# Will this change to a Trainium2 kernel pass its check?

The kernel runs 3 model parts in a row (loftr, wavlm, wan) on the 8 cores of one Trainium2 chip. It is written with Tile and Bass and kept as a source tree under src/, which a build step joins into one file. The check builds it, runs it in the instruction-level simulator with the race detector on, and compares the outputs with a reference. The source before the change passes.

## The change

~~~diff
--- a/src/common/attend.py
+++ b/src/common/attend.py
@@ -1,13 +1,14 @@
 from concourse import mybir
 from src.common import softmax
 BF16 = mybir.dt.bfloat16
-def weights(h, k, *, score, banks, p, pT, neg, total, turn_banks):
+def weights(h, k, *, score, banks, p, pT, neg, total, turn_banks, fill):
     nc, pe, act, dve = h.nc, h.pe, h.act, h.dve
     scored = []
     for b, bank in enumerate(banks):
         for i in range(2):
             ins = score(2 * b + i, bank[:, i * 256 : (i + 1) * 256])
         scored.append(pe.up(ins))
+    fill(3)
     done = {}
     exps = {}
     def maxima(b):
@@ -29,6 +30,8 @@
         view = bank[:, 0:384].bitcast(BF16)
         for i in range(3):
             pair = part * 3 + i
+            if pair in (2, 4):
+                fill(1)
             pe.wait(dve, ready[pair // 2])
             for rt in range(2):
                 at = (i * 2 + rt) * 128
--- a/src/schedule.py
+++ b/src/schedule.py
@@ -82,19 +82,18 @@
     wavlm.feed_forward(h, k, w)
     x.scatter(*((flat(w[f"w_parts{c}"]), flat(w[f"w_part{c}"])) for c in range(2)))
     y0.send(x, l["l_ynat"], w["w_parts1"][:, :, :, :])
-    wan.modulation(h, k, n, 1)
-    x.gather((n["n_modg1"][:, :].rearrange("p (r c) -> p r c", r=8), n["n_msend1"][:, :]))
     wan.rope_tables(h, k, n)
-    wan.keep_warm(h, k, 14)
-    with s.block(h, "stream_cq1", gate=w["w_parts1"]):
-        wan_loads.square(s, n, ins, "cq", range(1, 2))
+    wan.keep_warm(h, k, 8)
+    with s.block(h, "stream_cq3", gate=w["w_parts1"]):
+        wan_loads.square(s, n, ins, "cq", range(3, 4))
     wavlm.finish(h, k, w)
     wan.input_norm(h, k, n, w)
     x.gather((flat(n["n_ng"]), flat3(n["n_wn"])))
-    wan.spread_rest(h, n)
-    wan.keep_warm(h, k, 20)
-    with s.block(h, "stream_cq3", gate=n["n_ng"]):
-        wan_loads.square(s, n, ins, "cq", range(2, 4))
+    wan.modulation(h, k, n, 1)
+    x.gather((n["n_modg1"][:, :].rearrange("p (r c) -> p r c", r=8), n["n_msend1"][:, :]))
+    wan.keep_warm(h, k, 10)
+    with s.block(h, "stream_cq1", gate=n["n_ng"]):
+        wan_loads.square(s, n, ins, "cq", range(1, 3))
         wan_loads.square(s, n, ins, "o", range(0, 2))
     wan.queries_keys(h, k, n)
     x.gather((n["n_sg"][:, :], n["n_srow"][:, :]), pattern="R p f -> S (R p) f")
@@ -109,6 +108,7 @@
     wan.self_attention(h, k, n)
     x.scatter((flat(n["n_recv"]), flat(n["n_send"])))
     wan.keep_warm(h, k, 14)
+    wan.spread_rest(h, n)
     wan.zeros(h, n)
     wavlm.rows_out(h, k, w)
     with s.block(h, "stream_last", gate=n["n_recv"]):
--- a/src/wan/tokens.py
+++ b/src/wan/tokens.py
@@ -34,6 +34,7 @@
         h, banks=h.bank[2:4], w=quarters(t, "o"), x=mix, bias=t["n_bias"][:, 0, :], pick=k["pick64"],
         ready=[lambda: pe.wait(dve, mixB), lambda: None])
     pe.holds(*(t[f"n_wo{q}"] for q in range(4)), t["n_recv"], at=done[1])
+    filler(h, k, h.bank[5])(3)
     x2 = gated(h, t, banks=h.bank[2:4], done=done, gate=GATE1, base=lambda b: y, out="n_x2")
     counts = []
     for b in range(2):
@@ -56,6 +57,7 @@
             kk = 6 * b + i
             ins = nc.tensor.matmul(total, lhsT=k["ones"][:, :], rhs=t["n_sq"][:, kk, :], start=kk == 0, stop=kk == KT - 1)
     act.wait(pe, pe.up(ins))
+    filler(h, k, h.bank[0])(4)
     scale = norms.rsqrt(h, t["n_rs"][:, :], total, 1.0 / D, EPS, factor=math.log(SCALE))
     dve.wait(act, scale)
     rs = t["n_rs"][:, :].unsqueeze(1).unsqueeze(1).to_broadcast([128, 3, 2, N])
@@ -75,7 +77,8 @@
             )
         return ins
     done = attend.weights(
-        h, k, score=score, banks=h.bank[0:3], p=t["n_p2"], pT=t["n_pT2"], neg=t["n_neg"], total=t["n_tot"], turn_banks=h.bank[3:5]
+        h, k, score=score, banks=h.bank[0:3], p=t["n_p2"], pT=t["n_pT2"], neg=t["n_neg"], total=t["n_tot"], turn_banks=h.bank[3:5],
+        fill=filler(h, k, h.bank[7]),
     )
     for part in range(2):
         bank = h.bank[part]
--- a/src/wavlm/attend.py
+++ b/src/wavlm/attend.py
@@ -1,5 +1,6 @@
 from concourse import mybir
 from src.common import attend
+from src.common.warm import filler
 from src.wavlm.config import N
 BF16 = mybir.dt.bfloat16
 def window_attention(h, k, t):
@@ -12,6 +13,7 @@
         )
     done = attend.weights(
         h, k, score=score, banks=h.bank[0:3], p=t["w_p"], pT=t["w_pT"], neg=t["w_neg"], total=t["w_sum"], turn_banks=h.bank[3:5],
+        fill=filler(h, k, h.bank[7]),
     )
     for part in range(2):
         bank = h.bank[part]
--- a/src/wavlm/layer.py
+++ b/src/wavlm/layer.py
@@ -24,7 +24,7 @@
 def attention(h, k, t):
     with h.section("wavlm_attend"):
         attend.window_attention(h, k, t)
-        h.pe.holds(*_names(t, "kg", "qbd", "pos", "p", "vn", "pT"), k["ident"], k["flip"], *h.bank[0:5])
+        h.pe.holds(*_names(t, "kg", "qbd", "pos", "p", "vn", "pT"), k["ident"], k["flip"], *h.bank[0:5], h.bank[7])
         h.act.holds(*_names(t, "p", "pT", "neg", "sum", "mixT"), *h.bank[0:5])
         h.dve.holds(*_names(t, "p", "pT", "neg", "sum", "mixT"), *h.bank[0:5])
 def close_attention(h, k, t, src, view):
~~~

## Review

The diff moves wan.modulation(h, k, n, 1), its gather and wan.spread_rest in src/schedule.py, and changes the order and the ranges of two load blocks. Starting from that hunk: in which order do the sections, gathers, scatters and stream blocks stand around it before the change, and which tiles gate the blocks?

~~~text
$ cat -n src/schedule.py | sed -n '58,137p'
58	    loftr.feed_forward(h, k, l)
59	    wavlm.project(h, s, k, w, l["l_y"], l["l_y"][:, :, 0:NA])
60	    window(x, w)
61	    loftr.rows_out(h, k, l)
62	    wan.keep_warm(h, k, 16)
63	    with s.block(h, "stream_raw", gate=w["w_vn"]):
64	        wavlm_loads.loads(s, w, ins, ("o",))
65	        wan_loads.mod_columns(h, s, n, ins, 0)
66	        wavlm_loads.ffn_loads(s, w, ins)
67	        wan_loads.slot_columns(h, s, n, ins)
68	    wavlm.attention(h, k, w)
69	    wavlm.vector_table(h, k, w)
70	    wan.cond(h, k, n)
71	    wan.modulation(h, k, n, 0)
72	    x.gather((n["n_modg0"][:, :].rearrange("p (r c) -> p r c", r=8), n["n_msend0"][:, :]))
73	    wavlm.close_attention(h, k, w, l["l_y"], l["l_y"][:, :, 0:NA])
74	    x.gather(*((flat(w[f"w_xg{c}"]), flat3(w[f"w_nb{c}"])) for c in range(2)))
75	    wan.spread(h, k, n)
76	    wan.fold(h, n, range(0, 6))
77	    wan.keep_warm(h, k, 14)
78	    with s.block(h, "stream_mod", gate=w["w_xg1"], small=[s.late]):
79	        wan_loads.late_small(h, s.late, nc.sync, n, ins)
80	        wan_loads.mod_columns(h, s, n, ins, 1)
81	        wan_loads.square(s, n, ins, "cq", range(0, 1))
82	    wavlm.feed_forward(h, k, w)
83	    x.scatter(*((flat(w[f"w_parts{c}"]), flat(w[f"w_part{c}"])) for c in range(2)))
84	    y0.send(x, l["l_ynat"], w["w_parts1"][:, :, :, :])
85	    wan.modulation(h, k, n, 1)
86	    x.gather((n["n_modg1"][:, :].rearrange("p (r c) -> p r c", r=8), n["n_msend1"][:, :]))
87	    wan.rope_tables(h, k, n)
88	    wan.keep_warm(h, k, 14)
89	    with s.block(h, "stream_cq1", gate=w["w_parts1"]):
90	        wan_loads.square(s, n, ins, "cq", range(1, 2))
91	    wavlm.finish(h, k, w)
92	    wan.input_norm(h, k, n, w)
93	    x.gather((flat(n["n_ng"]), flat3(n["n_wn"])))
94	    wan.spread_rest(h, n)
95	    wan.keep_warm(h, k, 20)
96	    with s.block(h, "stream_cq3", gate=n["n_ng"]):
97	        wan_loads.square(s, n, ins, "cq", range(2, 4))
98	        wan_loads.square(s, n, ins, "o", range(0, 2))
99	    wan.queries_keys(h, k, n)
100	    x.gather((n["n_sg"][:, :], n["n_srow"][:, :]), pattern="R p f -> S (R p) f")
101	    x.after(n["n_sg"][:, :])
102	    x.gather((n["n_kv2g"][:, :, :, :, :].rearrange("p r t a c -> p r (t a c)"), flat3(n["n_kvs2"][:, :, :, :].rearrange("p t a c -> p t (a c)"))),
103	             stream="quiet")
104	    wan.values_rope(h, k, n)
105	    wan.keep_warm(h, k, 6, bank=5)
106	    x.settle("quiet")
107	    with s.block(h, "stream_co", gate=n["n_sg"]):
108	        wan_loads.square(s, n, ins, "o", range(2, 4))
109	    wan.self_attention(h, k, n)
110	    x.scatter((flat(n["n_recv"]), flat(n["n_send"])))
111	    wan.keep_warm(h, k, 14)
112	    wan.zeros(h, n)
113	    wavlm.rows_out(h, k, w)
114	    with s.block(h, "stream_last", gate=n["n_recv"]):
115	        wan_loads.square(s, n, ins, "co", range(0, 4))
116	    wan.token_stages(h, k, n, w)
117	    with s.block(h, "stream_ffn"):
118	        wan_loads.feed_forward(s, n, ins)
119	    x.gather(*((flat(n[f"n_hg{c}"]), flat3(n[f"n_h3{c}"])) for c in range(4)))
120	    y1.send(x, w["w_ynat"], n["n_hg3"][:, :, :, :])
121	    gate = nc.sync.keepalive_nop([nc.sync.lower_ap(n["n_hg3"][:, :, :, :])])
122	    with tc.issue_after(gate.ins):
123	        y0.store(nc.sync, outs[0][0 : 8 * NA, :], 0, NA)
124	        y0.store(nc.sync, outs[0][8 * NA :, :], NA, NB)
125	        y1.store(nc.sync, outs[1][:, :])
126	    wan.keep_warm(h, k, 12)
127	    x.settle_all()
128	    wan.feed_forward(h, k, n)
129	    x.scatter(*((flat(n[f"n_parts{c}"]), flat(n[f"n_part{c}"])) for c in range(4)))
130	    wan.finish(h, k, n)
131	    yall = [n[f"n_yall{b}"] for b in range(2)]
132	    x.direct([y[:, :, :] for y in yall], lambda rank: [(y[:, rank, :], n[f"n_ynat{b}"][:, :]) for b, y in enumerate(yall)],
133	             lambda rank: [0], "root")
134	    x.settle_all()
135	    for b, y in enumerate(yall):
136	        dst = outs[2][:, b * 768 : b * 768 + 768].rearrange("(r p) f -> p r f", p=NA)
137	        (nc.sync, nc.scalar)[b].dma_start(out=dst, in_=y[:, :, :])
~~~

Line 94 has spread_rest before keep_warm and stream_cq3, and line 109 self_attention, after which the change puts it. From the moved names: where are spread_rest, spread, modulation, and the tiles n_modg1 and n_msend1 defined, placed, written and read?

~~~text
$ grep -rnE 'spread_rest|def (spread|modulation|zeros|keep_warm|filler|input_norm|fold|self_attention|queries_keys|values_rope)\b|n_modg|n_msend|n_rest|n_mod\b|n_mod1|n_vecs?\b|"msend|"modg|wcq|n_cq|filler' src
src/wan/tokens.py:4:from src.common.warm import filler
src/wan/tokens.py:49:    pe.holds(*(t[f"n_wcq{q}"] for q in range(4)), at=done[1])
src/wan/tokens.py:114:        out=t["n_n"][:, :, :], kt=KT, n=N, eps=EPS, fill=filler(h, k, h.bank[5]), gaps=(5, 8),
src/wan/layer.py:13:def modulation(h, k, t, part):
src/wan/layer.py:14:    with h.section(f"wan_mod{part}"):
src/wan/layer.py:17:        h.dve.holds(t[f"n_msend{part}"], k["vecs2"], h.bank[7])
src/wan/layer.py:18:def keep_warm(h, k, count, bank=7):
src/wan/layer.py:28:def spread(h, k, t):
src/wan/layer.py:32:        h.dve.holds(*_names(t, "mod0", "modg0", "mods", "bslot", "btmp"), k["vecs2"], k["percore"], h.bank[5])
src/wan/layer.py:33:def spread_rest(h, t):
src/wan/layer.py:34:    with h.section("wan_spread_rest"):
src/wan/layer.py:36:        h.dve.holds(*_names(t, "modg1", "mods"))
src/wan/layer.py:37:def fold(h, t, rows):
src/wan/layer.py:48:def input_norm(h, k, t, w):
src/wan/layer.py:54:def queries_keys(h, k, t):
src/wan/layer.py:60:def values_rope(h, k, t):
src/wan/layer.py:71:def self_attention(h, k, t):
src/wan/layer.py:78:def zeros(h, t):
src/wan/close.py:6:def input_norm(h, k, t, w, ready):
src/wan/plan.py:6:    *((f"n_wcq{q}", [128, 3, 1536], BF16, "W1", 36864 + 9216 * q) for q in range(4)),
src/wan/plan.py:23:    ("n_modg0", [128, 24], F32, "CK", 15456),
src/wan/plan.py:24:    ("n_modg1", [128, 48], F32, "CK", 15552),
src/wan/plan.py:30:    ("n_msend0", [128, 3], F32, "CK", 16160),
src/wan/plan.py:31:    ("n_msend1", [128, 6], F32, "CK", 16192),
src/wan/mod.py:25:    dve.up(nc.vector.tensor_tensor(t[f"n_msend{part}"][:, :], bank[:, 0:count], b, ALU.add))
src/wan/mod.py:26:def spread(h, t, part):
src/wan/mod.py:28:    g, m = t[f"n_modg{part}"], t["n_mods"]
src/wan/mod.py:56:def fold(h, t, rows):
src/wan/selfatt.py:4:from src.common.warm import filler
src/wan/selfatt.py:29:    fill = filler(h, k, h.bank[0])
src/wavlm/layer.py:19:def zeros(h, k, t):
src/wavlm/close.py:3:from src.common.warm import filler
src/wavlm/close.py:11:        out=t["w_c"][:, :, :], kt=KT, n=N, eps=EPS, fill=filler(h, k, h.bank[2]),
src/schedule.py:72:    x.gather((n["n_modg0"][:, :].rearrange("p (r c) -> p r c", r=8), n["n_msend0"][:, :]))
src/schedule.py:86:    x.gather((n["n_modg1"][:, :].rearrange("p (r c) -> p r c", r=8), n["n_msend1"][:, :]))
src/schedule.py:94:    wan.spread_rest(h, n)
src/common/warm.py:6:def filler(h, k, bank):
src/common/ffn.py:42:def fold(h, k, *, parts, bias, bank, first=0):
src/loftr/layer.py:2:from src.common.warm import filler, warm
src/loftr/layer.py:64:        mixed = attend.mix(h, k, t, filler(h, k, h.bank[1]))
(42 lines in all)
~~~

The grep placed modulation at src/wan/layer.py 13-17, spread_rest at 33-36, and n_modg1 and n_msend1 in buffer CK at 15552 and 16192. Going by these section definitions: which engines does each section hold which tiles and banks on, above all banks 0, 5 and 7 that the new fillers use?

~~~text
$ cat -n src/wan/layer.py | sed -n '1,80p'
1	from src.common import ffn
2	from src.common.lanes import GELU
3	from src.common.warm import warm
4	from src.wan import close, crosskv, mod, qkv, rope, selfatt, tokens
5	from src.wan.config import B_UP, KA, KB, KT, QA, QB, UP_ROWS, UP_TILES
6	def _names(t, *ns):
7	    return [t["n_" + n] for n in ns]
8	def cond(h, k, t):
9	    with h.section("wan_cond"):
10	        mod.silu(h, k, t)
11	        h.act.holds(t["n_mods"], k["vecs2"])
12	        h.dve.holds(*_names(t, "sc", "mods"), k["vecs2"])
13	def modulation(h, k, t, part):
14	    with h.section(f"wan_mod{part}"):
15	        mod.columns(h, k, t, h.bank[7], part)
16	        h.pe.holds(*_names(t, f"wmod{part}", "sc"), h.bank[7])
17	        h.dve.holds(t[f"n_msend{part}"], k["vecs2"], h.bank[7])
18	def keep_warm(h, k, count, bank=7):
19	    with h.section("warm"):
20	        warm(h, k, h.bank[bank], count)
21	        h.pe.holds(k["ident"], h.bank[bank])
22	def mem_columns(h, k, t):
23	    with h.section("wan_mem"):
24	        crosskv.turn_mem(h, k, t, h.bank[0:3])
25	        h.pe.holds(*_names(t, "mem", "memT"), k["ident"], *h.bank[0:3])
26	        h.act.holds(t["n_memT"], h.bank[1])
27	        h.dve.holds(t["n_memT"], h.bank[0], h.bank[2])
28	def spread(h, k, t):
29	    with h.section("wan_spread"):
30	        mod.slot_bias(h, k, t, h.bank[5], mod.spread(h, t, 0))
31	        h.pe.holds(*_names(t, "raw", "mod0"), h.bank[5])
32	        h.dve.holds(*_names(t, "mod0", "modg0", "mods", "bslot", "btmp"), k["vecs2"], k["percore"], h.bank[5])
33	def spread_rest(h, t):
34	    with h.section("wan_spread_rest"):
35	        mod.spread(h, t, 1)
36	        h.dve.holds(*_names(t, "modg1", "mods"))
37	def fold(h, t, rows):
38	    with h.section("wan_fold"):
39	        mod.fold(h, t, rows)
40	        h.act.holds(*_names(t, "raw", "mods", "junk32"))
41	        h.dve.holds(*_names(t, "raw", "mods", "wf", "junk32"))
42	def rope_tables(h, k, t):
43	    with h.section("wan_tables"):
44	        rope.tables(h, k, t, h.bank[4:6])
45	        h.pe.holds(t["n_dup"], k["ident"], *h.bank[4:6])
46	        h.act.holds(t["n_cs"], h.bank[5])
47	        h.dve.holds(*_names(t, "csn", "dup", "cs"), h.bank[4])
48	def input_norm(h, k, t, w):
49	    with h.section("wan_input"):
50	        close.input_norm(h, k, t, w, lambda i: None)
51	        h.pe.holds(w["w_y"], w["w_sq"], k["ones"], *h.bank[6:8])
52	        h.act.holds(w["w_c"], w["w_sq"], w["w_rs"], h.bank[7])
53	        h.dve.holds(w["w_y"], w["w_c"], w["w_rs"], t["n_wn"], *h.bank[6:8])
54	def queries_keys(h, k, t):
55	    with h.section("wan_qk"):
56	        qkv.project(h, k, t)
57	        h.pe.holds(*_names(t, "ng", "wf", "sqr"), k["cols"], *h.bank[0:6])
58	        h.act.holds(*_names(t, "sqr", "bslot"), *h.bank[0:6])
59	        h.dve.holds(*_names(t, "kq", "bslot"), k["vecs2"], *h.bank[0:6])
60	def values_rope(h, k, t):
61	    with h.section("wan_rope"):
62	        done = []
63	        for i, slot in enumerate((KA, KB, QA, QB)):
64	            done.append(rope.rotate(
65	                h, k, t, at=qkv.AT[slot], n=qkv.WIDTH[slot], bank=h.bank[i], buffer=i % 2, free=done[i - 2] if i > 1 else 0,
66	                table=512 if slot == QB else 0))
67	        qkv.values(h, t)
68	        h.pe.holds(*_names(t, "ng", "wf", "kq"), k["swap"], *h.bank[0:4], *h.bank[6:8])
69	        h.act.holds(t["n_v"], *h.bank[6:8])
70	        h.dve.holds(*_names(t, "v", "kq", "cs", "t1", "t2", "rot"), *h.bank[0:4], *h.bank[6:8])
71	def self_attention(h, k, t):
72	    with h.section("wan_selfatt"):
73	        keys, rq = selfatt.scales(h, k, t)
74	        selfatt.attention(h, k, t, keys, rq)
75	        h.pe.holds(*_names(t, "sg", "rot", "p", "v", "pT"), k["ones"], k["ident"], *h.bank)
76	        h.act.holds(*_names(t, "rk", "rq", "p", "neg", "tot", "pT", "send", "bslot"), *h.bank)
77	        h.dve.holds(*_names(t, "rk", "rq", "rot", "p", "neg", "tot", "pT", "send", "bslot"), k["percore"], *h.bank)
78	def zeros(h, t):
79	    with h.section("wan_zeros"):
80	        h.pool.up(h.nc.gpsimd.memset(t["n_q2p"][:, :, 1:3, :], 0.0))
~~~

Also named by the first grep, line 4 of src/wan/tokens.py imports filler, and the diff adds three fillers there on banks 5, 0 and 7. What do the new fill places follow and precede on the tensor engine, and which reads of those banks are still open there?

~~~text
$ cat -n src/wan/tokens.py | sed -n '1,80p'
1	import math
2	from concourse import mybir
3	from src.common import attend, matmul, norms
4	from src.common.warm import filler
5	from src.wan.crosskv import pieces
6	from src.wan.config import D, EPS, GATE1, KT, N, SCALE, SCALE2, SHIFT2
7	ALU, ACT = mybir.AluOpType, mybir.ActivationFunctionType
8	def tiles(bank, n=N):
9	    return bank[:, 0 : 6 * n].rearrange("p (k n) -> p k n", n=n)
10	def quarters(t, name):
11	    return lambda k: t[f"n_w{name}{k // 3}"][:, k % 3, :]
12	def gated(h, t, *, banks, done, gate, base, out, at=0):
13	    nc, dve = h.nc, h.dve
14	    counts = []
15	    for b, bank in enumerate(banks):
16	        cols = slice(at + 6 * b, at + 6 * b + 6)
17	        dve.wait(h.pe, done[b])
18	        dve.then(nc.vector.tensor_tensor(
19	            t[out][:, cols, :], tiles(bank), t["n_mods"][:, gate + 6 * b : gate + 6 * b + 6].unsqueeze(2).to_broadcast([128, 6, N]), ALU.mult))
20	        counts.append(dve.up(nc.vector.tensor_tensor(t[out][:, cols, :], t[out][:, cols, :], base(b), ALU.add)))
21	    return counts
22	def halves(wait, counts):
23	    return [lambda c=c: wait(c) for c in counts]
24	def output(h, k, t, y, meanwhile):
25	    nc, pe, act, dve = h.nc, h.pe, h.act, h.dve
26	    recv = t["n_recv"]
27	    pairs = recv[:, :, :, :].rearrange("p (j e) a n -> p j e a n", e=2)
28	    mixB = dve.up(nc.vector.tensor_tensor(t["n_mixB"][:, :, :], pairs[:, :, 0, 1, :], pairs[:, :, 1, 1, :], ALU.add))
29	    meanwhile()
30	    def mix(head):
31	        j, i = divmod(head, 3)
32	        return t["n_mixB"][:, j, :] if i == 1 else recv[:, 2 * j + i // 2, 0, :]
33	    done = matmul.square(
34	        h, banks=h.bank[2:4], w=quarters(t, "o"), x=mix, bias=t["n_bias"][:, 0, :], pick=k["pick64"],
35	        ready=[lambda: pe.wait(dve, mixB), lambda: None])
36	    pe.holds(*(t[f"n_wo{q}"] for q in range(4)), t["n_recv"], at=done[1])
37	    x2 = gated(h, t, banks=h.bank[2:4], done=done, gate=GATE1, base=lambda b: y, out="n_x2")
38	    counts = []
39	    for b in range(2):
40	        act.wait(dve, x2[b])
41	        counts.append(act.up(nc.scalar.copy(t["n_x2b"][:, 6 * b : 6 * b + 6, :], t["n_x2"][:, 6 * b : 6 * b + 6, :])))
42	    return counts
43	def queries(h, k, t, x2b):
44	    nc, pe, act, dve = h.nc, h.pe, h.act, h.dve
45	    banks = h.bank[5:7]
46	    done = matmul.square(
47	        h, banks=banks, w=quarters(t, "cq"), x=t["n_x2b"], bias=t["n_bias"][:, 1, :], pick=k["pick64"],
48	        ready=halves(lambda c: pe.wait(act, c), x2b))
49	    pe.holds(*(t[f"n_wcq{q}"] for q in range(4)), at=done[1])
50	    total = h.bank[7][:, 0:N]
51	    for b, bank in enumerate(banks):
52	        act.wait(pe, done[b])
53	        sq = act.up(nc.scalar.activation(t["n_sq"][:, 6 * b : 6 * b + 6, :], tiles(bank), ACT.Square))
54	        pe.wait(act, sq)
55	        for i in range(6):
56	            kk = 6 * b + i
57	            ins = nc.tensor.matmul(total, lhsT=k["ones"][:, :], rhs=t["n_sq"][:, kk, :], start=kk == 0, stop=kk == KT - 1)
58	    act.wait(pe, pe.up(ins))
59	    scale = norms.rsqrt(h, t["n_rs"][:, :], total, 1.0 / D, EPS, factor=math.log(SCALE))
60	    dve.wait(act, scale)
61	    rs = t["n_rs"][:, :].unsqueeze(1).unsqueeze(1).to_broadcast([128, 3, 2, N])
62	    for b, bank in enumerate(banks):
63	        out = t["n_q2p"][:, 3 * b : 3 * b + 3, 0:4:3, :]
64	        ins = nc.vector.tensor_tensor(out, bank[:, 0:384].rearrange("p (a e n) -> p a e n", e=2, n=N), rs, ALU.mult)
65	    return dve.up(ins)
66	def cross(h, k, t, q):
67	    have = []
68	    nc, pe, act, dve = h.nc, h.pe, h.act, h.dve
69	    pe.wait(dve, q)
70	    def score(pair, out):
71	        for hh in range(2):
72	            ins = nc.tensor.matmul(
73	                out, lhsT=t["n_q2p"][:, pair, 2 * hh : 2 * hh + 2, :], rhs=t["n_k2T"][:, 2 * pair + hh, :],
74	                start=hh == 0, stop=hh == 1, skip_group_check=True,
75	            )
76	        return ins
77	    done = attend.weights(
78	        h, k, score=score, banks=h.bank[0:3], p=t["n_p2"], pT=t["n_pT2"], neg=t["n_neg"], total=t["n_tot"], turn_banks=h.bank[3:5]
79	    )
80	    for part in range(2):
~~~

In queries, total is bank 7 (line 50) and the new fill(4), inserted before line 59, writes bank 0; output writes banks 2 and 3. Wan sections were cut at line 80 of src/wan/layer.py; tokens' holds lie further on. Does token_stages hold banks 0, 5 and 7 and k['ident'] on the engines, and do sections named there put other readers on bank 0 or 5?

~~~text
$ cat -n src/wan/layer.py | sed -n '78,125p'
78	def zeros(h, t):
79	    with h.section("wan_zeros"):
80	        h.pool.up(h.nc.gpsimd.memset(t["n_q2p"][:, :, 1:3, :], 0.0))
81	        h.pool.holds(t["n_q2p"])
82	def token_stages(h, k, t, w):
83	    with h.section("wan_tokens"):
84	        x2b = tokens.output(h, k, t, w["w_y"][:, :, :], lambda: crosskv.normal_keys(h, k, t))
85	        crosskv.turn_keys(h, k, t, [h.bank[i] for i in (0, 1, 4)])
86	        q = tokens.queries(h, k, t, x2b)
87	        cmix = tokens.cross(h, k, t, q)
88	        x3b = tokens.cross_output(h, k, t, cmix)
89	        tokens.second_norm(h, k, t, x3b)
90	        h.table(GELU)
91	        h.pe.holds(*_names(t, "mixB", "bias", "x2b", "sq", "q2p", "k2T", "p2", "pT2", "kv2g", "cmix", "wco0", "wco1", "wco2", "wco3", "x3b"))
92	        h.pe.holds(k["pick64"], k["ones"], k["ident"], *h.bank)
93	        h.act.holds(*_names(t, "x2", "x2b", "sq", "rs", "p2", "neg", "tot", "pT2", "cmix", "x3", "x3b", "c", "n", "mods", "kv2g", "junk", "r2", "gg", "k2T"), *h.bank)
94	        h.dve.holds(*_names(t, "mixB", "x2", "mods", "q2p", "rs", "neg", "tot", "p2", "pT2", "cmix", "x3", "c", "n", "kv2g", "gg", "r2", "k2T"), w["w_y"], k["vecs2"], *h.bank)
95	def feed_forward(h, k, t):
96	    with h.section("wan_ffn"):
97	        bias = k["vecs2"][:, B_UP : B_UP + 5]
98	        x = _names(t, *(f"hg{c}" for c in range(4)))
99	        have = ffn.up(h, x=x, w=t["n_wup"], bias=bias, hid=t["n_hid"], tiles=UP_TILES, rows=UP_ROWS, banks=h.bank)
100	        h.pool.wait(h.act, have[0])
101	        for b in range(2):
102	            ins = h.nc.gpsimd.memset(t[f"n_yall{b}"][:, :, :], 0.0)
103	        h.pool.up(ins)
104	        h.pool.holds(*_names(t, "yall0", "yall1"))
105	        part = _names(t, *(f"part{c}" for c in range(4)))
106	        ffn.down(h, hid=t["n_hid"], w=t["n_wdown"], part=part, tiles=UP_TILES, rows=UP_ROWS, banks=h.bank, have=have, reuse=UP_TILES)
107	        h.pe.holds(*x, *_names(t, "wup", "wdown", "hid"), *h.bank)
108	        h.act.holds(t["n_hid"], k["vecs2"], *h.bank)
109	        h.dve.holds(*h.bank)
110	def finish(h, k, t):
111	    with h.section("wan_finish"):
112	        close.finish(h, k, t)
113	        h.pe.holds(*_names(t, "parts0", "parts1", "parts2", "parts3", "bias", "y"), k["pick64"], k["ident"], *h.bank[0:4])
114	        h.act.holds(*_names(t, "x2", "y"), *h.bank[0:4])
115	        h.dve.holds(*_names(t, "x2", "x3", "mods"), *h.bank[0:4])
~~~

Yes: token_stages holds all banks, and line 85 gives turn_keys banks 0, 1 and 4 just before queries. The fill(4) into bank 0 could therefore overwrite a transposed key not yet copied out. In src/wan/crosskv.py, imported at line 4: which engine copies each of those banks, and what does the tensor engine wait on afterwards?

~~~text
$ cat -n src/wan/crosskv.py | sed -n '22,85p'
22	    nc, pe = h.nc, h.pe
23	    counts = []
24	    for tt, bank in enumerate(banks):
25	        out = bank[:, 0:384]
26	        nc.tensor.matmul(out, lhsT=k["ones"][0:1, :], rhs=t["n_bckv"][0:1, :], start=True, stop=False)
27	        for kk in range(12):
28	            ins = nc.tensor.matmul(out, lhsT=t["n_memT"][:, kk, tt * 128 : tt * 128 + 128], rhs=t["n_wckv"][:, kk, :], start=False, stop=kk == 11)
29	        counts.append(pe.up(ins))
30	    return counts
31	def store(h, t, banks, counts):
32	    nc, act, dve = h.nc, h.act, h.dve
33	    for tt, bank in enumerate(banks):
34	        lane, copy = (act, nc.scalar.copy) if tt else (dve, nc.vector.tensor_copy)
35	        lane.wait(h.pe, counts[tt])
36	        lane.holds(t["n_kvs2"], at=lane.up(copy(t["n_kvs2"][:, tt, :, :], bank[:, 0:384].rearrange("p (a c) -> p a c", a=2))))
37	def pieces(head):
38	    core, at = divmod(head * 128, 192)
39	    return [(core, at, 128, 0)] if at <= 64 else [(core, at, 64, 0), (core + 1, 0, 64, 64)]
40	def _rows(t, tt):
41	    return t["n_kv2g"][:, :, tt, 0, :]
42	def normal_keys(h, k, t):
43	    nc, act, dve = h.nc, h.act, h.dve
44	    vecs = k["vecs2"]
45	    nc.vector.tensor_tensor(t["n_gg"][:, :], vecs[:, G_CQ : G_CQ + 12], vecs[:, G_CK : G_CK + 12], ALU.mult)
46	    for tt in range(2):
47	        junk = t["n_junk"][:, :].rearrange("p (r c) -> p r c", r=8)
48	        act.then(nc.scalar.activation(junk, _rows(t, tt), ACT.Square, accum_out=t["n_r2"][:, tt : tt + 1]))
49	    dve.wait(act, norms.rsqrt(h, t["n_r2"][:, :], t["n_r2"][:, :], 1.0 / D, EPS))
50	    for tt in range(2):
51	        ins = nc.vector.tensor_scalar(_rows(t, tt), _rows(t, tt), t["n_r2"][:, tt : tt + 1], None, ALU.mult)
52	    dve.up(ins)
53	def turn_keys(h, k, t, banks):
54	    nc, pe, act, dve = h.nc, h.pe, h.act, h.dve
55	    pe.wait(dve, dve.n)
56	    act.wait(dve, dve.n)
57	    for b, bank in enumerate(banks):
58	        view = bank[:, :].bitcast(BF16)
59	        for i in range(4):
60	            head = b * 4 + i
61	            for tt in range(2):
62	                for core, c, width, row in pieces(head):
63	                    out = view[row : row + width, i * 256 + tt * 128 : i * 256 + tt * 128 + 128]
64	                    ins = nc.tensor.transpose(out, _rows(t, tt)[:, core, c : c + width], k["ident"][:, :])
65	        turned = pe.up(ins)
66	        lane = act if b % 2 else dve
67	        lane.wait(pe, turned)
68	        for i in range(4):
69	            head = b * 4 + i
70	            out, src, g = t["n_k2T"][:, head, :], view[:, i * 256 : i * 256 + 256], t["n_gg"][:, head : head + 1]
71	            if lane is act:
72	                ins = nc.scalar.activation(out, src, ACT.Copy, scale=g)
73	            else:
74	                ins = nc.vector.tensor_scalar(out, src, g, None, ALU.mult)
75	        lane.up(ins)
~~~

src/wan/crosskv.py 66 and 74 let dve copy bank 0 and act copy bank 1, and no later tensor-engine wait on those copies stands in turn_keys. Hence a hazard: fill(4) at bank 0 overtakes the dve copy. What does filler, named in src/common/warm.py by the earlier grep, write, and does it wait on anything itself?

~~~text
$ grep -rnE '.*' src/common/warm.py
1:def warm(h, k, bank, count):
2:    rhs = k["ident"][:, :].unsqueeze(1).to_broadcast([128, 4, 128])
3:    for _ in range(count):
4:        ins = h.nc.tensor.matmul(bank[:, :], lhsT=k["ident"][:, :], rhs=rhs, start=True, stop=True)
5:    return h.pe.up(ins)
6:def filler(h, k, bank):
7:    def fill(count):
8:        if count:
9:            warm(h, k, bank, count)
10:    return fill
~~~

Besides filler, the order between line 85 and the new fill depends on matmul.square and its waits, called at src/wan/tokens.py 46-48. Which waits does src/common/matmul.py put on the tensor engine, and could one of them reach the count of the dve copy of bank 0?

~~~text
$ grep -rnE '.*' src/common/matmul.py
1:from concourse import mybir
2:BF16 = mybir.dt.bfloat16
3:def bias_cols(nc, out, bias, pick, tiles, n, first=0):
4:    rows = bias.shape[0]
5:    return nc.tensor.matmul(
6:        out, lhsT=bias, rhs=pick[0:rows, first : first + tiles, 0:n], start=True, stop=False, skip_group_check=True
7:    )
8:def weight_cols(nc, bank, w, x, ks, tiles, n, first=0, wait=None, last=True):
9:    ins = None
10:    for t in range(tiles):
11:        for k in ks:
12:            if wait is not None:
13:                wait(t, k)
14:            ins = nc.tensor.matmul(
15:                bank[:, t * n : (t + 1) * n],
16:                lhsT=(w(k) if callable(w) else w[:, k, :])[:, (first + t) * 128 : (first + t + 1) * 128],
17:                rhs=x(k) if callable(x) else x[:, k, :],
18:                start=False,
19:                stop=last and k == ks[-1],
20:                skip_group_check=True,
21:            )
22:    return ins
23:def transposes(nc, outs, ins, identity):
24:    last = None
25:    for o, i in zip(outs, ins):
26:        last = nc.tensor.transpose(o, i, identity)
27:    return last
28:def token_rows(nc, banks, x, w, bias, ones, kt, n, width, wait=None):
29:    for i, bank in enumerate(banks):
30:        cols = slice(i * width, (i + 1) * width)
31:        out = bank[0:n, 0:width]
32:        nc.tensor.matmul(out, lhsT=ones[0:1, 0:n], rhs=bias[0:1, cols], start=True, stop=False)
33:        for k in range(kt):
34:            if wait is not None:
35:                wait(i, k)
36:            ins = nc.tensor.matmul(out, lhsT=x[:, k, 0:n], rhs=w[:, k, cols], start=False, stop=k == kt - 1)
37:    return ins
38:def square(h, *, banks, w, x, bias, pick, ready, n=64):
39:    counts = []
40:    for b, bank in enumerate(banks):
(48 lines in all)
~~~

pe.wait, dve.then and lane.up are defined by the lanes module that src/wan/layer.py imports at line 2. What do wait, up and then emit in src/common/lanes.py, and could up or wait carry an order beyond the named engine and count?

~~~text
$ grep -rnE '.*' src/common/lanes.py
1:from contextlib import contextmanager
2:LN_EXP, GELU = "natural_log_exp_and_others", "gelu_apprx_tanh_and_others"
3:class Lane:
4:    def __init__(self, tc, engine, name):
5:        self.e, self.sem, self.n, self.held = engine, tc.alloc_semaphore(name), 0, []
6:    def up(self, ins, by=1):
7:        ins.then_inc(self.sem, by)
8:        self.n += by
9:        return self.n
10:    def then(self, ins):
11:        self.wait(self, self.up(ins))
12:        return self.n
13:    def wait(self, lane, count):
14:        if count:
15:            self.e.wait_ge(lane.sem, count)
16:    def holds(self, *tensors, at=None):
17:        self.held.append((at, [t[:] for t in tensors]))
18:class Hands:
19:    def __init__(self, tc):
20:        self.tc, self.nc = tc, tc.nc
21:        nc = tc.nc
22:        self.pe, self.act, self.dve, self.pool = (
23:            Lane(tc, e, n) for e, n in ((nc.tensor, "pe"), (nc.scalar, "act"), (nc.vector, "dve"), (nc.gpsimd, "pool"))
24:        )
25:        self.sp = Lane(tc, nc.sync, "sp")
26:        self.lanes = [self.pe, self.act, self.dve, self.pool, self.sp]
27:        self._me = {}
28:        self.bank = [nc.alloc_psum_tensor(f"bank{i}", [128, 512]) for i in range(8)]
29:    def me(self, engine):
30:        key = str(engine.engine)
31:        if key not in self._me:
32:            self._me[key] = engine.partition_id()
33:        return self._me[key]
34:    def table(self, name):
35:        self.nc.scalar.preload_act_table_set(name)
36:    @contextmanager
37:    def section(self, name, extra=()):
38:        done = {}
39:        lanes = [*self.lanes, *extra]
40:        for lane in lanes:
(49 lines in all)
~~~

filler writes the full bank without any wait (warm.py 4), and Lane.wait tests one named semaphore (lanes.py 13-15). Both outputs stopped at line 40, inside square and inside section. Which waits stand in matmul.py 38-48, and what orders sections and their holds in lanes.py 36-49?

~~~text
$ grep -rnE 'ready\[|ready:|counts\b|critical|held|add_dep|lane\.|lanes\b|yield|tile_|done\[|weight_cols\(|first_half|range\(2\)|bias_cols\(' src/common
src/common/stream.py:2:from src.common.lanes import Lane
src/common/stream.py:17:            yield
src/common/stream.py:22:        if lane.n:
src/common/stream.py:23:            engine.wait_ge(lane.sem, lane.n)
src/common/stream.py:24:        lane.up(engine.dma_start(out=dst, in_=src), 16)
src/common/stream.py:25:        lane.holds(holds, at=lane.n)
src/common/stream.py:26:        return lane, lane.n
src/common/lanes.py:5:        self.e, self.sem, self.n, self.held = engine, tc.alloc_semaphore(name), 0, []
src/common/lanes.py:15:            self.e.wait_ge(lane.sem, count)
src/common/lanes.py:17:        self.held.append((at, [t[:] for t in tensors]))
src/common/lanes.py:26:        self.lanes = [self.pe, self.act, self.dve, self.pool, self.sp]
src/common/lanes.py:39:        lanes = [*self.lanes, *extra]
src/common/lanes.py:40:        for lane in lanes:
src/common/lanes.py:41:            lane.n, lane.held = 0, []
src/common/lanes.py:42:        with self.tc.tile_critical(name=name, done=done):
src/common/lanes.py:43:            yield
src/common/lanes.py:44:            for lane in lanes:
src/common/lanes.py:45:                assert lane.n or not lane.held, f"{name}: {lane.sem} holds tensors but never counts"
src/common/lanes.py:46:                if lane.n:
src/common/lanes.py:47:                    done[(lane.sem, lane.n)] = []
src/common/lanes.py:48:                for at, tensors in lane.held:
src/common/lanes.py:49:                    done.setdefault((lane.sem, at or lane.n), []).extend(tensors)
src/common/root.py:8:        lane.up(engine.dma_start(out=dst, in_=src), 16)
src/common/root.py:9:        lane.holds(self.all, zero)
src/common/vectors.py:6:        lane.up(engine.dma_start(out=rows[row : row + n, :], in_=vec.rearrange("(n p) -> n p", p=128)), 16)
src/common/ffn.py:6:    counts = []
src/common/ffn.py:17:                counts.append(act.up(nc.scalar.activation(
src/common/ffn.py:19:    return counts
src/common/ffn.py:36:        lane.wait(pe, done)
src/common/ffn.py:38:        out.append((lane, lane.up(copy(dst[:, :, n % CHUNK, :], bank[:, :].rearrange("p (s t) -> p s t", s=8)))))
src/common/matmul.py:3:def bias_cols(nc, out, bias, pick, tiles, n, first=0):
src/common/matmul.py:8:def weight_cols(nc, bank, w, x, ks, tiles, n, first=0, wait=None, last=True):
src/common/matmul.py:39:    counts = []
src/common/matmul.py:41:        bias_cols(h.nc, bank[:, 0 : 6 * n], bias, pick, 6, n, first=6 * b)
src/common/matmul.py:42:    for half in range(2):
src/common/matmul.py:43:        ready[half]()
src/common/matmul.py:45:            ins = weight_cols(h.nc, bank, w, x, range(6 * half, 6 * half + 6), 6, n, first=6 * b, last=half == 1)
src/common/matmul.py:47:                counts.append(h.pe.up(ins))
src/common/matmul.py:48:    return counts
src/common/attend.py:8:        for i in range(2):
(44 lines in all)
~~~

The diff also moves the reader of n_wmod1 behind the load of n_wcq3 and keeps n_modg1 longer; plan.py, shown by the earlier grep, sets the addresses. Do n_wmod1, the n_wcq quarters, n_modg1 or n_msend1 share bytes with tiles that are live across the new positions?

~~~text
$ cat -n src/wan/plan.py | sed -n '1,80p'
1	from src.common.arena import BF16, F32
2	ROWS = [
3	    ("n_wmod0", [128, 12, 384], BF16, "W1", 36864),
4	    ("n_wmod1", [128, 12, 768], BF16, "W1", 46080),
5	    *((f"n_wo{q}", [128, 3, 1536], BF16, "W1", 9216 * q) for q in range(4)),
6	    *((f"n_wcq{q}", [128, 3, 1536], BF16, "W1", 36864 + 9216 * q) for q in range(4)),
7	    *((f"n_wco{q}", [128, 3, 1536], BF16, "W2", 9216 * q) for q in range(4)),
8	    ("n_wup", [128, 12, 560], BF16, "W1", 0),
9	    ("n_wdown", [112, 5, 1536], BF16, "W1", 13440),
10	    *((f"n_hg{c}", [128, 8, 3, 64], BF16, "W1", 36864 + 3072 * c) for c in range(4)),
11	    *((f"n_part{c}", [128, 8, 3, 64], BF16, "W1", 49152 + 3072 * c) for c in range(4)),
12	    *((f"n_parts{c}", [128, 8, 3, 64], BF16, "W1", 61440 + 3072 * c) for c in range(4)),
13	    ("n_raw", [128, 12, 3, 256], BF16, "W1", 0),
14	    ("n_wckv", [128, 12, 384], BF16, "WM", 18432),
15	    ("n_wf", [128, 6, 6, 128], BF16, "WF", 0),
16	    ("n_mem", [128, 2, 1536], BF16, "W2", 36864),
17	    ("n_memT", [128, 12, 256], BF16, "W2", 27648),
18	    ("n_junk", [128, 1536], BF16, "AC", 33472),
19	    ("n_junk32", [128, 2, 3, 128], F32, "W2", 30720),
20	    ("n_kvs2", [128, 2, 2, 192], BF16, "WM", 12288),
21	    ("n_kv2g", [128, 8, 2, 2, 192], BF16, "WM", 0),
22	    ("n_k2T", [128, 12, 256], BF16, "WM", 12288),
23	    ("n_modg0", [128, 24], F32, "CK", 15456),
24	    ("n_modg1", [128, 48], F32, "CK", 15552),
25	    ("n_mods", [128, 72], F32, "CK", 15744),
26	    ("n_sc", [128, 12], BF16, "CK", 16032),
27	    ("n_mod0", [128, 12], BF16, "CK", 16064),
28	    ("n_bslot", [128, 8], F32, "CK", 16096),
29	    ("n_btmp", [128, 6], F32, "CK", 16320),
30	    ("n_msend0", [128, 3], F32, "CK", 16160),
31	    ("n_msend1", [128, 6], F32, "CK", 16192),
32	    ("n_gg", [128, 12], F32, "CK", 16224),
33	    ("n_r2", [128, 2], F32, "CK", 16288),
34	    ("n_bias", [12, 4, 128], BF16, "CK", 7264),
35	    ("n_bckv", [1, 384], BF16, "CK", 5152),
36	    ("n_wn", [128, 6, 64], BF16, "AC", 29888),
37	    ("n_ng", [128, 8, 6, 64], BF16, "W2", 18432),
38	    ("n_csn", [128, 12, 64], BF16, "W1", 64512),
39	    ("n_dup", [128, 12, 128], BF16, "W2", 24576),
40	    ("n_cs", [128, 2, 768], BF16, "WM", 24576),
41	    ("n_kq", [128, 1792], BF16, "AC", 0),
42	    ("n_rot", [128, 1792], BF16, "AC", 3584),
43	    ("n_sqr", [128, 2, 512], BF16, "AC", 7168),
44	    ("n_t1", [128, 2, 512], BF16, "AC", 9216),
45	    ("n_t2", [128, 2, 512], BF16, "AC", 33472),
46	    ("n_rk", [128, 512], F32, "AC", 11264),
47	    ("n_p", [128, 3, 512], BF16, "AC", 13312),
48	    ("n_v", [128, 4, 256], BF16, "AC", 16384),
49	    ("n_pT", [128, 4, 768], BF16, "WM", 18432),
50	    ("n_srow", [1, 1024], BF16, "AC", 25280),
51	    ("n_sg", [8, 1024], BF16, "AC", 31424),
52	    ("n_neg", [128, 6], F32, "AC", 23296),
53	    ("n_tot", [128, 6], F32, "AC", 23328),
54	    ("n_rq", [128, 6], F32, "AC", 23360),
55	    ("n_send", [128, 8, 2, 64], BF16, "AC", 18432),
56	    ("n_recv", [128, 8, 2, 64], BF16, "AC", 20480),
57	    ("n_mixB", [128, 4, 64], BF16, "AC", 22784),
58	    ("n_x2", [128, 12, 64], F32, "W2", 36864),
59	    ("n_x2b", [128, 12, 64], BF16, "W2", 39936),
60	    ("n_x3", [128, 12, 64], F32, "W2", 41472),
61	    ("n_x3b", [128, 12, 64], BF16, "W2", 44544),
62	    ("n_q2p", [128, 6, 4, 64], BF16, "AC", 0),
63	    ("n_p2", [128, 6, 256], BF16, "AC", 3072),
64	    ("n_pT2", [128, 12, 128], BF16, "AC", 6144),
65	    ("n_cmix", [128, 12, 64], BF16, "AC", 9216),
66	    ("n_c", [128, 12, 64], F32, "AC", 10752),
67	    ("n_sq", [128, 12, 64], BF16, "AC", 13824),
68	    ("n_n", [128, 12, 64], BF16, "AC", 15360),
69	    *((f"n_h3{c}", [128, 3, 64], BF16, "AC", 16896 + 384 * c) for c in range(4)),
70	    ("n_rs", [128, 64], F32, "AC", 22528),
71	    ("n_hid", [112, 5, 512], BF16, "WM", 18432),
72	    ("n_y", [128, 12, 64], BF16, "AC", 0),
73	    ("n_ynat0", [64, 768], BF16, "AC", 3072),
74	    ("n_ynat1", [64, 768], BF16, "AC", 4608),
75	    ("n_yall0", [64, 8, 768], BF16, "WM", 0),
76	    ("n_yall1", [64, 8, 768], BF16, "AC", 6144),
77	]
~~~

matmul.py 43 waits just on what ready brings, the act counts of x2b, and lanes.py 42 makes the section one critical block. n_wmod1 covers n_wcq1 and n_wcq2, both now loaded after modulation; n_wcq3 shares 64512 with n_csn. Do wavlm or loftr tiles share W1 there, or CK from 15552?

~~~text
$ grep -rnE '"W1", *[^)]*\)|"CK", *(15[0-9]{3}|16[0-9]{3})' src
src/wan/plan.py:3:    ("n_wmod0", [128, 12, 384], BF16, "W1", 36864),
src/wan/plan.py:4:    ("n_wmod1", [128, 12, 768], BF16, "W1", 46080),
src/wan/plan.py:5:    *((f"n_wo{q}", [128, 3, 1536], BF16, "W1", 9216 * q) for q in range(4)),
src/wan/plan.py:6:    *((f"n_wcq{q}", [128, 3, 1536], BF16, "W1", 36864 + 9216 * q) for q in range(4)),
src/wan/plan.py:8:    ("n_wup", [128, 12, 560], BF16, "W1", 0),
src/wan/plan.py:9:    ("n_wdown", [112, 5, 1536], BF16, "W1", 13440),
src/wan/plan.py:10:    *((f"n_hg{c}", [128, 8, 3, 64], BF16, "W1", 36864 + 3072 * c) for c in range(4)),
src/wan/plan.py:11:    *((f"n_part{c}", [128, 8, 3, 64], BF16, "W1", 49152 + 3072 * c) for c in range(4)),
src/wan/plan.py:12:    *((f"n_parts{c}", [128, 8, 3, 64], BF16, "W1", 61440 + 3072 * c) for c in range(4)),
src/wan/plan.py:13:    ("n_raw", [128, 12, 3, 256], BF16, "W1", 0),
src/wan/plan.py:23:    ("n_modg0", [128, 24], F32, "CK", 15456),
src/wan/plan.py:24:    ("n_modg1", [128, 48], F32, "CK", 15552),
src/wan/plan.py:25:    ("n_mods", [128, 72], F32, "CK", 15744),
src/wan/plan.py:26:    ("n_sc", [128, 12], BF16, "CK", 16032),
src/wan/plan.py:27:    ("n_mod0", [128, 12], BF16, "CK", 16064),
src/wan/plan.py:28:    ("n_bslot", [128, 8], F32, "CK", 16096),
src/wan/plan.py:29:    ("n_btmp", [128, 6], F32, "CK", 16320),
src/wan/plan.py:30:    ("n_msend0", [128, 3], F32, "CK", 16160),
src/wan/plan.py:31:    ("n_msend1", [128, 6], F32, "CK", 16192),
src/wan/plan.py:32:    ("n_gg", [128, 12], F32, "CK", 16224),
src/wan/plan.py:33:    ("n_r2", [128, 2], F32, "CK", 16288),
src/wan/plan.py:38:    ("n_csn", [128, 12, 64], BF16, "W1", 64512),
src/common/consts.py:19:    ("cols", [128, 4], BF16, "CK", 16128),
src/loftr/plan.py:3:    ("l_wk", [128, 6, 768], BF16, "W1", 0),
src/loftr/plan.py:4:    ("l_wv", [128, 6, 768], BF16, "W1", 9216),
src/loftr/plan.py:5:    ("l_wq", [128, 6, 768], BF16, "W1", 18432),
src/loftr/plan.py:6:    ("l_wo", [128, 6, 768], BF16, "W1", 27648),
src/loftr/plan.py:7:    ("l_wup", [128, 6, 1536], BF16, "W1", 36864),
src/loftr/plan.py:8:    ("l_wdown", [128, 12, 768], BF16, "W1", 55296),
~~~

The last result listed no wavlm tile in W1; the loftr tiles l_wup and l_wdown overlap the n_wcq and n_wmod1 ranges. In CK from 15552 up, wan rows and cols at 16128 stand. The stream queues and tile slot waits stay open. Does the check report bank 0 between the filler and the dve copy?

## Verdict

1. The change moves modulation 1, its gather and spread_rest later, reorders the cq loads and adds fillers on banks 7, 5 and 0.
2. plan.py 4 and 6: n_wmod1 spans 46080 to 64512 (12*768*2 = 18432 bytes), exactly n_wcq1 and n_wcq2. Both now load after modulation. n_wcq3 begins at 64512, on n_csn, whose section rope_tables stands before that load. n_modg1 keeps its own bytes, 15552 to 15744. Stream queues and slot waits were not read and remain open, likely harmless.
3. Bank 7 in cross: tokens.py 69 waits for q, which dve raises after waiting for scale, so act has read total. Bank 7 in wavlm is newly held by the section. Bank 5 in output precedes queries on the same engine; no earlier reader of it was seen in this section.
4. Bank 0: crosskv.py 57-75 transposes keys into banks 0, 1 and 4; dve copies bank 0 into n_k2T. Before, the reuse of bank 0 in cross followed pe.wait(dve, q), behind that copy on dve.
5. Now fill(4) writes all of bank 0 (warm.py 4) before that wait. The wait at crosskv.py 55 is for dve work issued before the key copies; the waits after the key transposes are x2b and sq, both act counts. x2b follows x2, issued on dve before the copy; of the key copies, sq follows the one of bank 1, on act. The section is one critical block (lanes.py 42), so the order between its instructions is left to the kernel's own waits.
6. This weighs most: nothing orders the dve read of bank 0 before the filler's write, a data race.

Forecast: data race.

## The check

~~~text
tile_stack_loftr_wavlm_wan.py: 40 modules, 2064 lines
E   concourse.bass_interp.WorkerRaceCondition: Worker process crashed during simulation: 1 (exit code 1), 2 (exit code 1), 3 (exit code 1), 4 (exit code 1), 5 (exit code 1), 6 (exit code 1), 7 (exit code 1), 8 (exit code 1)
E   Worker 1 raised bass_rust.PsumBankConflict: PSUM bank conflict (core 0): PE WRITE(bank0) and the earlier DVE READ(bank0) both use PSUM bank 0, partitions 0-31, and nothing orders them: the earlier instruction is DVE instruction #170 and engine PE is only synchronized with DVE instructions through #166. Two engines may not access one 2048-byte PSUM bank within the same 32-partition quadrant at the same time, reads included and whether or not their bytes overlap (here partitions 0-127 on DVE and 0-127 on PE): the bank is one single-ported RAM per partition and the hardware does not arbitrate. On trn2 the NEFF runs to completion and NRT reports TRAINIUM_NC_ERROR_TYPE_PSUM_COLLISION (NRT_EXEC_COMPLETED_WITH_ERR, code 1004), a colliding read can return corrupted data and a colliding Activation or DVE write is mostly dropped; measured for every pairing of a PE write, an Activation read or write and a DVE read or write in one block, clean across quadrants and across banks. Order the two with a semaphore wait, or put them on different banks. (neuron-cc's scheduler fences such pairs, in a
E   Prior Instruction I-4493 : DVE TensorScalarPtr out=[dt.bfloat16@timed_kernel/n_k2T_221_set+768:[[3072, 128], [1, 256]]] in=[dt.bfloat16@bank0_set+768:[[1024, 128], [1, 256]], dt.float32@timed_kernel/n_gg_231_set+3:[[12, 128], [1, 1]]] op0=AluOpType.mult reverse0=False op1=AluOpType.bypass reverse1=False apply_transpose=False is_tensor_scalar_addr=False is_scalar_tensor_tensor=False is_tensor_tensor_scan=False negate_second_output=False  update:S[dve]++1 layer=timed_kernel
E   Current Instruction I-4693 :  PE Matmult out=[dt.float32@bank0_set:[[512, 128], [1, 512]]] in=[dt.bfloat16@timed_kernel/ident_94_set:[[128, 128], [0, 4], [1, 128]], dt.bfloat16@timed_kernel/ident_94_set:[[128, 128], [1, 128]]] start_tensor_calc=True stop_tensor_calc=True tile_size=(128, 128) tile_position=(0, 0)  layer=timed_kernel
E   Prior READ AP: PhysicalAccessPattern(ap=[[1024, 128], [1, 256]], offset=768, dtype=dt.bfloat16, dynamic_ap_info=None, memref='bank0', memsetref='bank0_set', shape_register=None, bass_ap=None)
E   Current WRITE AP: PhysicalAccessPattern(ap=[[512, 128], [1, 512]], offset=0, dtype=dt.float32, dynamic_ap_info=None, memref='bank0', memsetref='bank0_set', shape_register=None, bass_ap=None)
E   Prior Instruction Traceback:
E     File "test_sim_stack_loftr_wavlm_wan.py", line 1161, in test_tile_stack_loftr_wavlm_wan
E       _rtest()
E     File "test_sim_stack_loftr_wavlm_wan.py", line 867, in test_tile_stack_loftr_wavlm_wan
E       _ret = tile_stack_loftr_wavlm_wan_kernel(tc, ins, outs)
E     File "src/main.py:17, in tile_stack_loftr_wavlm_wan_kernel
E       schedule__run(tc, ins, outs)
E     File "src/schedule.py:116, in schedule__run
E       wan_layer__token_stages(h, k, n, w)
E     File "src/wan/layer.py:85, in wan_layer__token_stages
E       wan_crosskv__turn_keys(h, k, t, [h.bank[i] for i in (0, 1, 4)])
E     File "src/wan/crosskv.py:74, in wan_crosskv__turn_keys
E       ins = nc.vector.tensor_scalar(out, src, g, None, wan_crosskv__ALU.mult)
E   Current Instruction Traceback:
E     File "test_sim_stack_loftr_wavlm_wan.py", line 1161, in test_tile_stack_loftr_wavlm_wan
E       _rtest()
E     File "test_sim_stack_loftr_wavlm_wan.py", line 867, in test_tile_stack_loftr_wavlm_wan
E       _ret = tile_stack_loftr_wavlm_wan_kernel(tc, ins, outs)
E     File "src/main.py:17, in tile_stack_loftr_wavlm_wan_kernel
E       schedule__run(tc, ins, outs)
E     File "src/schedule.py:116, in schedule__run
E       wan_layer__token_stages(h, k, n, w)
E     File "src/wan/layer.py:86, in wan_layer__token_stages
E       q = wan_tokens__queries(h, k, t, x2b)
E     File "src/wan/tokens.py:60, in wan_tokens__queries
E       common_warm__filler(h, k, h.bank[0])(4)
E     File "src/common/warm.py:9, in fill
E       common_warm__warm(h, k, bank, count)
E     File "src/common/warm.py:4, in common_warm__warm
E       ins = h.nc.tensor.matmul(bank[:, :], lhsT=k["ident"][:, :], rhs=rhs, start=True, stop=True)
E   (The other workers' errors are in this exception's `raised`, and on stderr.)
1 failed
~~~

## Finding the cause

Yes: the message names the PE filler write and the DVE read of bank 0, with PE synchronized through DVE #166, not #170. One way out is a bank whose earlier readers on other engines are covered by a wait ahead of the filler; bank 3, read by dve in gated (tokens.py 17-20), is a candidate. In weights, what uses turn_banks, banks 3 and 4 in cross, and after which waits?

~~~text
$ cat -n src/common/attend.py | sed -n '1,60p'
1	from concourse import mybir
2	from src.common import softmax
3	BF16 = mybir.dt.bfloat16
4	def weights(h, k, *, score, banks, p, pT, neg, total, turn_banks, fill):
5	    nc, pe, act, dve = h.nc, h.pe, h.act, h.dve
6	    scored = []
7	    for b, bank in enumerate(banks):
8	        for i in range(2):
9	            ins = score(2 * b + i, bank[:, i * 256 : (i + 1) * 256])
10	        scored.append(pe.up(ins))
11	    fill(3)
12	    done = {}
13	    exps = {}
14	    def maxima(b):
15	        dve.wait(pe, scored[b])
16	        top = softmax.row_max(h, banks[b][:, :].rearrange("p (a r) -> p a r", a=2), neg[:, 2 * b : 2 * b + 2])
17	        act.wait(dve, top)
18	        for pair in (2 * b, 2 * b + 1):
19	            src = banks[b][:, (pair % 2) * 256 : (pair % 2) * 256 + 256]
20	            exps[pair] = softmax.row_exp(h, src, p[:, pair, :], neg[:, pair : pair + 1], total[:, pair : pair + 1])
21	    def normal(b):
22	        dve.wait(act, exps[2 * b + 1])
23	        return softmax.divide(h, p, total, slice(2 * b, 2 * b + 2))
24	    maxima(0)
25	    maxima(1)
26	    ready = [normal(0)]
27	    maxima(2)
28	    ready += [normal(1), normal(2)]
29	    for part, bank in enumerate(turn_banks):
30	        view = bank[:, 0:384].bitcast(BF16)
31	        for i in range(3):
32	            pair = part * 3 + i
33	            if pair in (2, 4):
34	                fill(1)
35	            pe.wait(dve, ready[pair // 2])
36	            for rt in range(2):
37	                at = (i * 2 + rt) * 128
38	                ins = nc.tensor.transpose(view[:, at : at + 128], p[:, pair, rt * 128 : (rt + 1) * 128], k["ident"][:, :])
39	        turned = pe.up(ins)
40	        lane, copy = (act, nc.scalar.copy) if part else (dve, nc.vector.tensor_copy)
41	        lane.wait(pe, turned)
42	        done[part] = (lane, lane.up(copy(pT[:, part * 6 : part * 6 + 6, :], view.rearrange("p (a t) -> p a t", t=128))))
43	    return done
~~~

weights writes turn_banks on the tensor engine at attend.py 38 and lets dve and act copy them at 40-42, all later than queries. In wan_tokens, bank 3 is read earlier by dve in gated, whose counts x2b passes on to the tensor engine. Does the filler run cleanly on bank 3, and does the rest of the change then pass?

The message names a PE write and an earlier DVE read of bank 0, with PE synchronized through DVE #166 while the read is #170. The read is the copy of transposed keys into n_k2T at crosskv.py 74, on dve for bank 0 (line 66). The write is the filler that the change added at tokens.py 60, through warm.py 4. The wait at crosskv.py 55 is for dve work issued before the key copies, and the waits after the key transposes are for act counts: x2b follows the x2 counts, which dve raises before the key copies, and sq comes after act's own copy of bank 1. None of these covers dve's copy of bank 0. Before the change, bank 0 was next written in cross, behind pe.wait(dve, q) at tokens.py 69, later than that copy. The added fill(4) on bank 0 runs ahead of that wait.

~~~diff
--- a/src/wan/tokens.py
+++ b/src/wan/tokens.py
@@ -57,7 +57,7 @@
             kk = 6 * b + i
             ins = nc.tensor.matmul(total, lhsT=k["ones"][:, :], rhs=t["n_sq"][:, kk, :], start=kk == 0, stop=kk == KT - 1)
     act.wait(pe, pe.up(ins))
-    filler(h, k, h.bank[0])(4)
+    filler(h, k, h.bank[3])(4)
     scale = norms.rsqrt(h, t["n_rs"][:, :], total, 1.0 / D, EPS, factor=math.log(SCALE))
     dve.wait(act, scale)
     rs = t["n_rs"][:, :].unsqueeze(1).unsqueeze(1).to_broadcast([128, 3, 2, N])
~~~

The kernel should pass: bank 3 was last read by dve in gated, and the tensor engine already waited for x2b, which act raises after waiting for those counts. The next writer of bank 3 is the tensor engine itself in cross. The warming length is unchanged.

~~~text
tile_stack_loftr_wavlm_wan.py: 40 modules, 2064 lines
Relative error of output 0 in the simulator: 3.018e-03
Relative error of output 1 in the simulator: 8.437e-03
Relative error of output 2 in the simulator: 8.076e-03
1 passed
~~~

## Why

The filler added at src/wan/tokens.py line 60 made the tensor engine write bank 0 with no wait covering the dve copy of bank 0 into n_k2T (src/wan/crosskv.py line 74). The waits ahead of it reach dve work before that copy (crosskv.py line 55, and x2b) and act's copy of bank 1 (sq). The run stopped with a PsumBankConflict: the read was DVE instruction #170, and PE was synchronized only through #166. With the filler on bank 3, that line alone altered, the kernel passed.

In these runs, a tensor-engine write to a bank that dve had read held where a wait ahead of it reached that read (bank 0 in cross behind q, bank 3 in queries behind x2b), and failed where none did (bank 0 in queries).

Read before the verdict: src/schedule.py:58-137, src/wan/layer.py:1-80, src/wan/tokens.py:1-80, src/wan/layer.py:78-125, src/wan/crosskv.py:22-85, src/wan/plan.py:1-80.
